# Will this change to a Trainium2 kernel pass its check?

The kernel runs 3 model parts in a row (gemma1b, dsv2, olmo1) on the 8 cores of one Trainium2 chip. It is written with Tile and Bass and kept as a source tree under src/, which a build step joins into one file. The check builds it, runs it in the instruction-level simulator with the race detector on, and compares the outputs with a reference. The source before the change passes.

## The change

~~~diff
--- a/src/common/ffn.py
+++ b/src/common/ffn.py
@@ -1,5 +1,5 @@
 from src.common.consts import ALU
-def lift(nc, s, banks, tiles, depth, gate, up, moving, act_fn, act, hidden, columns, split=0):
+def lift(nc, s, banks, tiles, depth, gate, up, moving, act_fn, act, hidden, columns, split=0, root=None):
     pe, sc, dve = s.pe, s.act, s.dve
     ring, counts, fulls = 3 if split else len(banks), [], {}
     def products(bank, at, w, m, ks):
@@ -22,15 +22,31 @@
                 nc.tensor.wait_ge(dve.sem, counts[i - ring])
             products(bank, 0, gate, m, range(depth))
             fulls[i] = pe.up(products(bank, 256, up, m, range(depth)))
-        nc.scalar.wait_ge(pe.sem, fulls[i])
-        if i >= ring:
-            nc.scalar.wait_ge(dve.sem, counts[i - ring])
-        lit = sc.up(nc.scalar.activation(act(i % ring)[:rows, :columns], bank[:rows, :columns], act_fn))
+        into, got = act(i % ring)[:rows, :columns], bank[:rows, :columns]
+        if root is not None:
+            nc.vector.wait_ge(pe.sem, fulls[i])
+            if i >= ring:
+                nc.vector.wait_ge(dve.sem, counts[i - ring])
+            nc.scalar.wait_ge(dve.sem, dve.up(times_root(nc, into, got, root)))
+        else:
+            nc.scalar.wait_ge(pe.sem, fulls[i])
+            if i >= ring:
+                nc.scalar.wait_ge(dve.sem, counts[i - ring])
+        lit = sc.up(nc.scalar.activation(into, got if root is None else into, act_fn))
         nc.vector.wait_ge(sc.sem, lit)
         counts.append(dve.up(nc.vector.tensor_tensor(hidden(m), act(i % ring)[:rows, :columns], second[:rows, at : at + columns], ALU.mult)))
         if i + ring >= len(tiles) and (not split or len(tiles) <= ring):
             s.free(dve, counts[-1], bank, *[second] * bool(wide))
     return counts
+def times_root(nc, out, gates, root):
+    rows, cores = out.shape[0], root.shape[1]
+    root = root[:rows]
+    if len(out.shape) == 2:
+        split = lambda ap: ap.rearrange("p (c t) -> p c t", c=cores)
+    else:
+        split = lambda ap: ap.rearrange("p i (c t) -> p i c t", c=cores)
+        root = root.unsqueeze(1).to_broadcast([rows, out.shape[1], *root.shape[1:]])
+    return nc.vector.tensor_tensor(split(out), split(gates), root, ALU.mult)
 def lift_waiting(nc, s, tiles, depth, gate, up, moving, place, columns):
     for i in tiles:
         bank, at = place(i)
@@ -38,17 +54,26 @@
             for k in range(depth):
                 last = nc.tensor.matmul(bank[: w(i, k).shape[-1], first : first + columns], w(i, k), moving(k), start=k == 0, stop=k == depth - 1)
     return s.pe.up(last)
-def leave_waiting(nc, s, groups, columns, act_fn, act, hidden):
-    ring, counts = act.shape[1], []
+def leave_waiting(nc, s, groups, columns, act_fn, act, hidden, root):
+    ring, dve, lit, counts = act.shape[1], s.dve, [], []
+    def views(j):
+        bank, tiles, rows = groups[j]
+        got = bank[:rows, : 2 * columns * len(tiles)].rearrange("p (i w c) -> p i w c", i=len(tiles), w=2)
+        return act[:rows, j % ring, : columns * len(tiles)].rearrange("p (i c) -> p i c", i=len(tiles)), got
+    def ready(j):
+        into, got = views(j)
+        if j >= ring:
+            nc.vector.wait_ge(dve.sem, counts[j - ring])
+        nc.scalar.wait_ge(dve.sem, dve.up(times_root(nc, into, got[:, :, 0, :], root)))
+        lit.append(s.act.up(nc.scalar.activation(into, into, act_fn)))
+    ready(0)
     for j, (bank, tiles, rows) in enumerate(groups):
-        n = len(tiles)
-        got = bank[:rows, : 2 * columns * n].rearrange("p (i w c) -> p i w c", i=n, w=2)
-        lit = act[:rows, j % ring, : columns * n].rearrange("p (i c) -> p i c", i=n)
-        if j >= ring:
-            nc.scalar.wait_ge(s.dve.sem, counts[j - ring])
-        nc.vector.wait_ge(s.act.sem, s.act.up(nc.scalar.activation(lit, got[:, :, 0, :], act_fn)))
-        counts.append(s.dve.up(nc.vector.tensor_tensor(hidden(tiles)[:rows], lit, got[:, :, 1, :], ALU.mult)))
-        s.free(s.dve, counts[-1], bank)
+        if j + 1 < len(groups):
+            ready(j + 1)
+        into, got = views(j)
+        nc.vector.wait_ge(s.act.sem, lit[j])
+        counts.append(dve.up(nc.vector.tensor_tensor(hidden(tiles)[:rows], into, got[:, :, 1, :], ALU.mult)))
+        s.free(dve, counts[-1], bank)
 def lower(nc, s, banks, outs, depth, down, hidden, ready, out, columns, view, halves=None, between=None, beside=None, sent=()):
     pe, sc, dve = s.pe, s.act, s.dve
     ring, freed, last_of = len(banks), [], {}
--- a/src/gemma1b/attn_out.py
+++ b/src/gemma1b/attn_out.py
@@ -1,12 +1,14 @@
-from src.common.consts import ALU, GELU, gain
+from src.common.consts import ALU, EPS, GELU, gain
 from src.common import norms
 from src.gemma1b.config import FIRST, HEADS, OWN, SPLIT, TILES, TURN
 def run(env, m):
     nc, lanes, c, b = env.nc, env.lanes, env.c, env.banks
-    uses = [m.ysums0, m.ysums1, c.ident, m.sq, m.xg, m.rs, m.rs2, m.t, m.xt, m.x1, m.x1b, m.h2, m.h2c, c.ones, c.gain, c.eps, *b[4:8]]
+    uses = [m.ysums0, m.ysums1, c.ident, m.sq, m.xg, m.rs, m.root, m.eps2, m.t, m.xt, m.xtg, m.ygg, m.gg, m.x1, m.x1b, m.h2, m.h2c, c.ones, c.gain, c.eps, *b[4:8]]
     with lanes.section("gemma.attn_out", uses) as s:
         s.warm()
         pe, act, dve = s.pe, s.act, s.dve
+        both = dve.up(nc.vector.tensor_tensor(m.gg[:], gain(c, "gemma1b_g_a2"), gain(c, "gemma1b_g_m"), ALU.mult))
+        xtg = dve.up(nc.vector.tensor_tensor(m.xtg[:], m.xt[:], norms.over_tokens(gain(c, "gemma1b_g_m"), OWN), ALU.mult))
         place = b[6][:, : OWN * TILES].rearrange("p (s n t) -> p s n t", s=2, n=TILES)
         for a, z, sums in ((0, SPLIT, m.ysums0), (SPLIT, TILES, m.ysums1)):
             for i in range(2):
@@ -20,28 +22,31 @@
         nc.tensor.wait_ge(act.sem, sq)
         total = pe.up(norms.total(nc, c.ones, b[7][:, :OWN], lambda k: m.sq[:, k, :], TILES))
         nc.vector.wait_ge(act.sem, sq)
-        gains = gain(c, "gemma1b_g_a2").unsqueeze(2).unsqueeze(3).to_broadcast([128, TILES, 2, TURN])
-        yg = dve.up(nc.vector.tensor_tensor(halves(m.xg[:]), y, gains, ALU.mult))
+        nc.vector.wait_ge(dve.sem, xtg)
+        for out, gains in ((m.ygg, m.gg[:]), (m.xg, gain(c, "gemma1b_g_a2"))):
+            yg = dve.up(nc.vector.tensor_tensor(halves(out[:]), y, gains.unsqueeze(2).unsqueeze(3).to_broadcast([128, TILES, 2, TURN]), ALU.mult))
         root = norms.root(nc, s, m.rs[:], b[7][:, :OWN], c.eps[:, 0:1], (pe, total))
         nc.vector.wait_ge(act.sem, root)
         nc.vector.wait_ge(dve.sem, yg)
-        groups, roots, gained = (slice(0, FIRST), slice(FIRST, OWN)), [], []
-        for g, out in zip(groups, (m.x1, m.x1b)):
-            n = g.stop - g.start
-            t = dve.up(nc.vector.tensor_tensor(m.t[:, :, g], m.xg[:, :, g], norms.over_tiles(m.rs[:, g], TILES), ALU.mult))
-            nc.vector.wait_ge(dve.sem, t)
+        groups = slice(0, FIRST), slice(FIRST, OWN)
+        times = lambda ap, g: nc.vector.tensor_tensor(m.t[:, :, g], ap[:, :, g], norms.over_tiles(m.rs[:, g], TILES), ALU.mult)
+        for g, out in zip(groups, (m.h2, m.h2c)):
+            nc.vector.wait_ge(dve.sem, dve.up(times(m.ygg, g)))
+            sent = dve.up(nc.vector.tensor_tensor(out[:], m.xtg[:, :, g], m.t[:, :, g], ALU.add))
+            s.free(dve, sent, out)
+        for g, out, bank in zip(groups, (m.x1, m.x1b), (b[5], b[4])):
+            nc.vector.wait_ge(dve.sem, sent)
+            nc.vector.wait_ge(dve.sem, dve.up(times(m.xg, g)))
             x1 = dve.up(nc.vector.tensor_tensor(out[:], m.xt[:, :, g], m.t[:, :, g], ALU.add))
             nc.scalar.wait_ge(dve.sem, x1)
             sq = act.up(norms.squares(nc, m.sq[:, :, g], out[:]))
-            nc.vector.wait_ge(dve.sem, x1)
-            gained.append(dve.up(nc.vector.tensor_tensor(m.xg[:, :, g], out[:], norms.over_tokens(gain(c, "gemma1b_g_m"), n), ALU.mult)))
             nc.tensor.wait_ge(act.sem, sq)
-            total = pe.up(norms.total(nc, c.ones, b[5][:, g] if g.start == 0 else b[4][:, g], lambda k: m.sq[:, k, g], TILES))
-            roots.append(norms.root(nc, s, m.rs2[:, g], b[5][:, g] if g.start == 0 else b[4][:, g], c.eps[:, 0:1], (pe, total)))
+            total = pe.up(norms.total(nc, c.ones, bank[:, g], lambda k: m.sq[:, k, g], TILES))
+            root = norms.root(nc, s, m.root[:, g], bank[:, g], c.eps[:, 0:1], (pe, total))
+        s.free(act, root, m.root)
         nc.scalar.preload_act_table_set(GELU)
-        for i, out in enumerate((m.h2, m.h2c)):
-            nc.vector.wait_ge(act.sem, roots[i])
-            nc.vector.wait_ge(dve.sem, gained[i])
-            s.free(dve, dve.up(nc.vector.tensor_tensor(out[:], m.xg[:, :, groups[i]], norms.over_tiles(m.rs2[:, groups[i]], TILES), ALU.mult)), out)
-        s.tick(dve)
+        nc.vector.wait_ge(act.sem, root)
+        for g, bank in zip(groups, (b[5], b[4])):
+            dve.up(nc.vector.tensor_scalar(m.eps2[:, g], bank[:, g], EPS[0], EPS[0], ALU.add, ALU.mult))
+        s.tick(act)
 
--- a/src/gemma1b/ffn.py
+++ b/src/gemma1b/ffn.py
@@ -10,10 +10,10 @@
 def _weights(m):
     gate = lambda i, k: m.gate[:, k, AT[i] : AT[i] + ROWS[i]]
     return gate, lambda i, k: m.up0[:, k, AT[i] : AT[i] + ROWS[i]] if k < LATE else m.up1[:, k - LATE, AT[i] : AT[i] + ROWS[i]]
-def _lift(nc, s, m, banks, tiles, hid, moving, columns):
+def _lift(nc, s, m, banks, tiles, hid, moving, columns, root):
     return ffn.lift(
         nc, s, banks, tiles, TILES, *_weights(m), moving,
-        ACT.Gelu_apprx_tanh, lambda i: m.act[:, i, :], lambda i: hid[: ROWS[i], i, :], columns,
+        ACT.Gelu_apprx_tanh, lambda i: m.act[:, i, :], lambda i: hid[: ROWS[i], i, :], columns, root=root,
     )
 def _down(m):
     return lambda n, k: m.down0[: ROWS[k], k, 128 * n : 128 * n + 128] if n < SPLIT else m.down1[: ROWS[k], k, 128 * (n - SPLIT) : 128 * (n - SPLIT) + 128]
@@ -25,11 +25,11 @@
     )
 def first(env, m, more, late):
     nc, b = env.nc, env.banks
-    uses = [m.hall, m.gate, m.up0, m.up1, m.down0, m.down1, m.act, m.hida, m.parta0, m.parta1, *b[:7]]
+    uses = [m.hall, m.roots, m.gate, m.up0, m.up1, m.down0, m.down1, m.act, m.hida, m.parta0, m.parta1, *b[:7]]
     uses += {id(t): t for t in more}.values()
     with env.lanes.section("gemma.ffn", uses) as s:
         s.warm()
-        ready = _lift(nc, s, m, b[0:3], TILES_ROWS, m.hida, lambda k: m.hall[:, :, k, :], 8 * FIRST)
+        ready = _lift(nc, s, m, b[0:3], TILES_ROWS, m.hida, lambda k: m.hall[:, :, k, :], 8 * FIRST, m.roots[:, :, :FIRST])
         out = ffn.in_halves(SPLIT, m.parta0, m.parta1)
         _lower(nc, s, m, b[3:7], range(TILES), m.hida, out, ready, 8 * FIRST, (SPLIT, m.parta0, m.parta1), lambda i: late(s, i))
 def lift_waiting(env, m, *tiles):
@@ -39,8 +39,8 @@
         ffn.lift_waiting(env.nc, s, tiles, TILES, *_weights(m), lambda k: m.hallc[:, :, k, :], place.get, MORE)
 def leave_waiting(env, m):
     groups = [(env.banks[b], tiles, ROWS[tiles[-1]]) for b, tiles in WAIT.items()]
-    with env.lanes.section("gemma.leave", [m.act, m.hidb, *(bank for bank, _, _ in groups)]) as s:
-        ffn.leave_waiting(env.nc, s, groups, MORE, ACT.Gelu_apprx_tanh, m.act, lambda tiles: m.hidb[:, tiles[0] : tiles[-1] + 1, :])
+    with env.lanes.section("gemma.leave", [m.act, m.hidb, m.roots, *(bank for bank, _, _ in groups)]) as s:
+        ffn.leave_waiting(env.nc, s, groups, MORE, ACT.Gelu_apprx_tanh, m.act, lambda tiles: m.hidb[:, tiles[0] : tiles[-1] + 1, :], m.roots[:, :, FIRST:])
 def lower_waiting(env, m):
     banks = [env.banks[i] for i in LOWER_WAIT]
     work = lambda s: ffn.lower_waiting(env.nc, s, range(len(banks) * 4), len(ROWS), _down(m), lambda k: m.hidb[: ROWS[k], k, :], lambda n: (banks[n // 4], MORE * (n % 4)), MORE)
--- a/src/gemma1b/fold.py
+++ b/src/gemma1b/fold.py
@@ -22,10 +22,13 @@
     nc, c, bank = env.nc, env.c, env.banks[6 if second else 5]
     t, sq, yg = _view(m, second)
     x1 = m.x1b if second else m.x1
-    with env.lanes.section("gemma.folded", [m.fold, m.fsq, m.rs2, x1, out, c.ones, c.eps, bank]) as s:
+    eps2 = m.eps2[:, FIRST:] if second else m.eps2[:, :FIRST]
+    with env.lanes.section("gemma.folded", [m.fold, m.fsq, m.rs2, m.eps2, x1, out, c.ident, c.ones, bank]) as s:
         s.warm()
-        total = s.pe.up(norms.total(nc, c.ones, bank[:, :t], lambda k: sq[:, k, :], TILES))
-        root = norms.root(nc, s, m.rs2[:, :t], bank[:, :t], c.eps[:, 0:1], (s.pe, total))
+        nc.tensor.matmul(bank[:, :t], c.ident[:, :], eps2, start=True, stop=False)
+        for k in range(TILES):
+            last = nc.tensor.matmul(bank[:, :t], c.ones[:, :], sq[:, k, :], start=False, stop=k == TILES - 1)
+        root = norms.root(nc, s, m.rs2[:, :t], bank[:, :t], 0.0, (s.pe, s.pe.up(last)))
         nc.vector.wait_ge(s.act.sem, root)
         scaled = s.dve.up(nc.vector.tensor_tensor(yg, yg, norms.over_tiles(m.rs2[:, :t], TILES), ALU.mult))
         nc.vector.wait_ge(s.dve.sem, scaled)
--- a/src/gemma1b/plan.py
+++ b/src/gemma1b/plan.py
@@ -50,6 +50,12 @@
     "x1b": (CONST + 1920, [128, 9, 16], F32),
     "hall": (A + 32800, [128, 8, 9, 32], BF16),
     "hallc": (A + 37408, [128, 8, 9, 16], BF16),
+    "roots": (A + 13280, [128, 8, 48], F32),
+    "eps2": (CONST + 2496, [128, 48], BF16),
+    "root": (A + 14912, [128, 48], F32),
+    "xtg": (A + 20544, [128, 9, 48], F32),
+    "ygg": (A + 22272, [128, 9, 48], F32),
+    "gg": (A + 24000, [128, 9], F32),
     "act": (A, [128, 3, 256], F32),
     "hida": (A + 3072, [128, 7, 256], BF16),
     "hidb": (A + 52096, [128, 7, 128], BF16),
--- a/src/schedule.py
+++ b/src/schedule.py
@@ -58,7 +58,7 @@
     rows = g_entry.own_rows(env.ins, g, pid), g_entry.query_rows(env.ins, g, pid)
     stream.run(([rows[0]], setup.own_angles(env.ins, t, pid), [wv], [rows[1]], [wq], setup.query_angles(env.ins, env.c, t, pid)))
     setup.identity(nc, env.lanes, env.c, t)
-    with Round(tc, [g.kvall[:], g.ysums0[:], g.ysums1[:], g.hall[:], g.hallc[:]]) as r:
+    with Round(tc, [g.kvall[:], g.ysums0[:], g.ysums1[:], g.hall[:], g.hallc[:], g.roots[:]]) as r:
         g_entry.own(env, g, t)
         setup.fill_gains(nc, env.lanes, env.arena, env.c, t)
         setup.fill_own(nc, env.lanes, env.arena, env.c, t)
@@ -77,13 +77,14 @@
         g_mix.run(env, g)
         r.scatter(1, g.yhead0[:])
         r.scatter(2, g.yhead1[:])
-        stream.sent(env.lanes, arrived=[g.ysums0, g.ysums1])
+        stream.sent(env.lanes)
         stream.gate()
         stream.batch(lifts[2])
         g_attn_out.run(env, g)
         r.gather(3, g.h2[:])
+        stream.sent(env.lanes, [g.pause])
         r.gather(4, g.h2c[:])
-        stream.sent(env.lanes, arrived=[g.hall])
+        r.gather(5, g.root[:], "R p t -> S p R t")
         ffn.warm(env, env.banks[7], g.gate, 5)
         setup.fill_rest(nc, env.lanes, env.arena, env.c, t)
 def gemma_ffn(env, g, d):
~~~

## Review

The change adds the tiles roots, eps2, root, xtg, ygg and gg to the plan. At which offsets do the older tiles of src/gemma1b/plan.py lie?

~~~text
$ cat -n src/gemma1b/plan.py | sed -n '1,80p'
1	from src.common.arena import BF16, CONST, F32, WEIGHT as W, WORK as A
2	TABLE = {
3	    "wk0": (W, [128, 4, 256], BF16),
4	    "wk1": (W + 2048, [128, 5, 256], BF16),
5	    "wv": (W + 4608, [128, 9, 256], BF16),
6	    "wq": (W + 9216, [128, 9, 256], BF16),
7	    "wo": (W + 13824, [128, 2, 1152], BF16),
8	    "gate": (W + 22080, [128, 9, 864], BF16),
9	    "up0": (W + 37632, [128, 4, 864], BF16),
10	    "up1": (W + 44544, [128, 5, 864], BF16),
11	    "down0": (W + 53184, [128, 7, 640], BF16),
12	    "down1": (W + 62144, [128, 7, 512], BF16),
13	    "xo": (A, [128, 1152], BF16),
14	    "xt": (A + 2304, [128, 9, 48], F32),
15	    "sq": (A + 4032, [128, 9, 48], BF16),
16	    "xg": (A + 4896, [128, 9, 48], F32),
17	    "rs": (A + 49600, [128, 48], F32),
18	    "kprod": (A + 6624, [128, 4, 48], F32),
19	    "ksq": (A + 7392, [128, 2, 48], BF16),
20	    "krs": (A + 7584, [128, 48], F32),
21	    "kvo": (A + 7776, [128, 4, 48], BF16),
22	    "kvall": (A + 8160, [128, 8, 4, 48], BF16),
23	    "xgo": (A + 11232, [128, 9, 48], BF16),
24	    "xq": (W + 69312, [128, 2, 1152], BF16),
25	    "sqq": (W + 73920, [128, 9, 192], BF16),
26	    "xgq": (A + 20544, [128, 9, 192], BF16),
27	    "vt": (A + 47008, [128, 2, 384], BF16),
28	    "v": (A + 43168, [128, 3, 256], BF16),
29	    "qprod": (A + 15168, [128, 4, 192], F32),
30	    "qsq": (A + 18240, [128, 2, 192], BF16),
31	    "rq": (A + 19008, [128, 2], F32),
32	    "rs2": (A + 19072, [128, 48], F32),
33	    "pause": (W + 79744, [128, 1024], BF16),
34	    "qt": (A + 19776, [128, 2, 192], BF16),
35	    "sm": (A + 20544, [128, 2, 384], F32),
36	    "p": (A + 23616, [128, 2, 384], BF16),
37	    "qraw": (A + 25920, [128, 2, 192], F32),
38	    "kraw": (A + 27456, [128, 2, 48], F32),
39	    "pt": (A + 28224, [128, 3, 192], BF16),
40	    "st": (A + 29376, [128, 16], F32),
41	    "mix": (A + 29440, [128, 2, 192], BF16),
42	    "yhead0": (A + 15168, [128, 8, 5, 24], BF16),
43	    "yhead1": (A + 17088, [128, 8, 4, 24], BF16),
44	    "ysums0": (A + 49792, [128, 8, 5, 24], BF16),
45	    "ysums1": (A + 51712, [128, 8, 4, 24], BF16),
46	    "t": (A + 30208, [128, 9, 48], F32),
47	    "h2": (A + 31936, [128, 9, 32], BF16),
48	    "h2c": (A + 32512, [128, 9, 16], BF16),
49	    "x1": (A + 45280, [128, 9, 32], F32),
50	    "x1b": (CONST + 1920, [128, 9, 16], F32),
51	    "hall": (A + 32800, [128, 8, 9, 32], BF16),
52	    "hallc": (A + 37408, [128, 8, 9, 16], BF16),
53	    "act": (A, [128, 3, 256], F32),
54	    "hida": (A + 3072, [128, 7, 256], BF16),
55	    "hidb": (A + 52096, [128, 7, 128], BF16),
56	    "parta0": (A + 6912, [128, 8, 5, 32], BF16),
57	    "parta1": (A + 9472, [128, 8, 4, 32], BF16),
58	    "partb": (A, [128, 8, 9, 16], BF16),
59	    "sumsa0": (A + 20544, [128, 8, 5, 32], BF16),
60	    "sumsa1": (A + 23104, [128, 8, 4, 32], BF16),
61	    "sumsb": (A + 49792, [128, 8, 9, 16], BF16),
62	    "fold": (A + 11520, [128, 9, 32], F32),
63	    "fsq": (A + 12672, [128, 9, 32], BF16),
64	    "nat": (A + 20736, [128, 1152], BF16),
65	}
~~~

The change edits the stage order in src/schedule.py, dropping two arrival lists. What does the schedule run before, between and after the edited lines?

~~~text
$ cat -n src/schedule.py | sed -n '1,80p'
1	import src.dsv2.attn_out as d_attn_out
2	import src.dsv2.ffn as d_ffn
3	import src.dsv2.fold as d_fold
4	import src.dsv2.keys as d_keys
5	import src.dsv2.latent as d_latent
6	import src.dsv2.layer as d_layer
7	import src.dsv2.mix as d_mix
8	import src.dsv2.output as d_output
9	import src.dsv2.plan as d_plan
10	import src.dsv2.queries as d_queries
11	import src.dsv2.scores as d_scores
12	import src.gemma1b.attn_out as g_attn_out
13	import src.gemma1b.entry as g_entry
14	import src.gemma1b.ffn as g_ffn
15	import src.gemma1b.fold as g_fold
16	import src.gemma1b.keys as g_keys
17	import src.gemma1b.layer as g_layer
18	import src.gemma1b.mix as g_mix
19	import src.gemma1b.output as g_output
20	import src.gemma1b.plan as g_plan
21	import src.gemma1b.queries as g_queries
22	import src.gemma1b.scores as g_scores
23	import src.olmo1.cache as o_cache
24	import src.olmo1.entry as o_entry
25	import src.olmo1.layer as o_layer
26	import src.olmo1.mix as o_mix
27	import src.olmo1.output as o_output
28	import src.olmo1.plan as o_plan
29	import src.olmo1.scores as o_scores
30	import src.olmo1.token as o_token
31	from src.common import ffn, setup
32	from src.common.consts import GELU, LOG_EXP, SILU
33	from src.common.env import Env
34	from src.common.exchange import Round, on_rank0
35	from src.dsv2.config import FOLDED, GEMMA_TILES, OWN, SPLIT
36	def run(tc, ins, outs, stack):
37	    env = Env(tc, ins, stack)
38	    nc = env.nc
39	    g = env.arena.lay("gemma", g_plan.TABLE)
40	    d = env.arena.lay("dsv2", d_plan.TABLE)
41	    o = env.arena.lay("olmo", o_plan.TABLE)
42	    t = setup.place(nc, env.arena)
43	    with tc.manual_schedule():
44	        gemma_attention(env, g, d, t)
45	        gemma_ffn(env, g, d)
46	        dsv2_attention(env, d, g, o)
47	        dsv2_out(env, d, g, o)
48	        dsv2_ffn(env, d, g, o)
49	        tail(env, g, d, o, outs)
50	def gemma_attention(env, g, d, t):
51	    nc, tc, stream = env.nc, env.tc, env.stream
52	    wk0, wk1, wq, wv, wo = g_layer.attention_loads(env, g)
53	    nc.scalar.preload_act_table_set(LOG_EXP)
54	    pid = nc.sync.partition_id()
55	    norm, *gains = setup.first_gains(env.ins, t)
56	    for loads in ([norm], [wk0], [wk1], gains):
57	        stream.batch(*loads, queue=nc.scalar)
58	    rows = g_entry.own_rows(env.ins, g, pid), g_entry.query_rows(env.ins, g, pid)
59	    stream.run(([rows[0]], setup.own_angles(env.ins, t, pid), [wv], [rows[1]], [wq], setup.query_angles(env.ins, env.c, t, pid)))
60	    setup.identity(nc, env.lanes, env.c, t)
61	    with Round(tc, [g.kvall[:], g.ysums0[:], g.ysums1[:], g.hall[:], g.hallc[:]]) as r:
62	        g_entry.own(env, g, t)
63	        setup.fill_gains(nc, env.lanes, env.arena, env.c, t)
64	        setup.fill_own(nc, env.lanes, env.arena, env.c, t)
65	        g_keys.run(env, g, t)
66	        r.gather(0, g.kvo[:])
67	        stream.sent(env.lanes)
68	        stream.gate()
69	        lifts = g_layer.lift_loads(env, g)
70	        stream.run(([wo], [lifts[0]], [lifts[1]]))
71	        setup.fill_queries(nc, env.lanes, env.arena, env.c, t)
72	        setup.mask(nc, env.lanes, env.c, t)
73	        g_queries.run(env, g)
74	        g_entry.residual(env, g)
75	        g_scores.run(env, g)
76	        setup.load_rest(nc, env.ins, env.c, t)
77	        g_mix.run(env, g)
78	        r.scatter(1, g.yhead0[:])
79	        r.scatter(2, g.yhead1[:])
80	        stream.sent(env.lanes, arrived=[g.ysums0, g.ysums1])
~~~

By src/gemma1b/plan.py roots takes A+13280 to A+14816, root A+14912 to A+15104, eps2 CONST+2496 to CONST+2592, just after x1b; xtg and ygg lie over sm, p. What follows line 80 of src/schedule.py?

~~~text
$ cat -n src/schedule.py | sed -n '80,150p'
80	        stream.sent(env.lanes, arrived=[g.ysums0, g.ysums1])
81	        stream.gate()
82	        stream.batch(lifts[2])
83	        g_attn_out.run(env, g)
84	        r.gather(3, g.h2[:])
85	        r.gather(4, g.h2c[:])
86	        stream.sent(env.lanes, arrived=[g.hall])
87	        ffn.warm(env, env.banks[7], g.gate, 5)
88	        setup.fill_rest(nc, env.lanes, env.arena, env.c, t)
89	def gemma_ffn(env, g, d):
90	    stream = env.stream
91	    stream.gate()
92	    down0, down1 = g_layer.lower_loads(env, g)
93	    more = d_layer.attention_loads(env, d)
94	    stream.run((down0, down1, [more["w_q"]], [more["w_kv"]], [more["w_lift"]], more["w_o"]))
95	    d_ffn.prepare(env, d.gate0, d.gate1, d.up0)
96	    d_keys.prepare(env, d)
97	    tensors, queries = d_layer.fold(env, d)
98	    def late(s, i):
99	        if i == 3:
100	            env.nc.scalar.preload_act_table_set(LOG_EXP)
101	        elif i > 4:
102	            queries(s, [i - 5])
103	    g_ffn.first(env, g, tensors, late)
104	def dsv2_attention(env, d, g, o):
105	    nc, tc, stream = env.nc, env.tc, env.stream
106	    lifts = d_layer.lift_loads(env, d)
107	    with Round(tc, [g.sumsa0[:], g.sumsa1[:], d.yall[:], d.latall[:]]) as r:
108	        r.scatter(0, g.parta0[:])
109	        r.scatter(1, g.parta1[:])
110	        stream.sent(env.lanes)
111	        stream.gate()
112	        stream.batch(lifts[0])
113	        g_ffn.lift_waiting(env, g, 0, 1, 2)
114	        g_fold.start(env, g, 0)
115	        g_fold.start(env, g, 1)
116	        g_fold.finish(env, g, False, d.y0a)
117	        g_ffn.lift_waiting(env, g, 3)
118	        r.gather(2, d.y0a[:])
119	        tensors, queries = d_layer.fold(env, d)
120	        d_latent.run(env, d, (tensors, lambda s: queries(s, range(FOLDED, GEMMA_TILES))))
121	        r.gather(3, d.lat[:])
122	        stream.sent(env.lanes)
123	        stream.gate()
124	        stream.run([load] for load in lifts[1:3])
125	        g_ffn.lift_waiting(env, g, 4, 5, 6)
126	        nc.scalar.preload_act_table_set(GELU)
127	        g_ffn.leave_waiting(env, g)
128	        d_ffn.prepare(env, d.up1)
129	        d_ffn.prepare_lower(env, d)
130	        stream.batch(lifts[3])
131	        nc.scalar.preload_act_table_set(LOG_EXP)
132	        d_queries.squares(env, d)
133	        d_queries.products(env, d)
134	        d_queries.turn(env, d)
135	        d_keys.rotary(env, d)
136	        d_keys.run(env, d)
137	    env.nc.gpsimd.tensor_copy(env.c.y0t[:, :, :OWN], d.y0a[:])
138	    d_scores.run(env, d, g_ffn.lower_waiting(env, g))
139	def dsv2_out(env, d, g, o):
140	    stream = env.stream
141	    with Round(env.tc, [d.sumsx[:], d.sums0[:], d.sums1[:], d.hall2a[:], d.hall2b[:], g.sumsb[:]]) as r:
142	        d_mix.start(env, d)
143	        r.scatter(0, d.partx[:])
144	        d_mix.products(env, d, 0)
145	        r.scatter(1, d.part0[:])
146	        d_mix.products(env, d, 1)
147	        r.scatter(2, d.part1[:])
148	        d_attn_out.run(env, d, False)
149	        r.gather(3, d.h2a[:])
150	        g_ffn.leave_lower(env, g)
~~~

The gather gets a pattern argument and two sent calls lose their arrivals. How do Round.gather and the receive wait work in src/common/exchange.py?

~~~text
$ cat -n src/common/exchange.py | sed -n '1,50p'
1	from concourse import mybir
2	from concourse.libnrt import get_dma_mask_from_physical, logical_to_physical_core_id, PhysicalAddress
3	CHIP = [list(range(8))]
4	class Round:
5	    OPEN = 3
6	    def __init__(self, tc, into):
7	        self.tc, self.into, self.open = tc, into, []
8	    def __enter__(self):
9	        self.ctx = self.tc.collective(replica_groups=CHIP, shared_outs=self.into, sems=2 * len(self.into))
10	        self.cc = self.ctx.__enter__()
11	        return self
12	    def __exit__(self, *exc):
13	        if exc[0] is None:
14	            self._end(0)
15	        return self.ctx.__exit__(*exc)
16	    def _end(self, but):
17	        while len(self.open) > but:
18	            sem, mine = self.open.pop(0)
19	            self.cc.wait_inc(sem, self.tc.nc.gpsimd.remote_dma_broadcast_local_sem_inc, acquire_for_writing=[mine], block_collective=True)
20	    def _send(self, i, mine, **how):
21	        self._end(self.OPEN)
22	        ended = self.cc.sems[len(self.into) + i]
23	        count = self.cc.remote_dma_broadcast_einops(self.into[i], mine, remote_sem=self.cc.sems[i], local_sem=ended, **how)
24	        self.open.append((ended, mine))
25	        self.cc.wait_inc(self.cc.sems[i], count, acquire=[self.into[i]])
26	    def gather(self, i, mine, pattern="R p n t -> S p R n t"):
27	        self._send(i, mine, repeat=pattern)
28	    def scatter(self, i, mine, pattern="R p S n t -> S p R n t"):
29	        self._send(i, mine, rearrange=pattern)
30	    def last_send(self):
31	        return self.cc.last_trigger
32	    def to_rank0(self, i, mine, place):
33	        tc, cc, every = self.tc, self.cc, self.into[i]
34	        for arm in tc.SwitchCoreId(engines=[mybir.EngineType.Pool], n=128):
35	            rank = arm.logical % 8
36	            if rank:
37	                pid, rid, mask = _route(arm, 0)
38	                cc.remote_dma(place(rank), mine, remote_sem=cc.sems[i], pid=pid, routing_id=rid, dma_engine_mask=mask)
39	            else:
40	                phys = [logical_to_physical_core_id(arm.logical + r, arm.node_id_4) for r in range(8)]
41	                total = sum(get_dma_mask_from_physical(p, phys[0]).bit_count() for p in phys[1:])
42	                cc.wait_inc(cc.sems[i], total, acquire=[every])
43	def _route(arm, rank):
44	    phys = logical_to_physical_core_id(arm.logical - arm.logical % 8 + rank, arm.node_id_4)
45	    to = PhysicalAddress.from_phys(phys, node_id=arm.node_id_4)
46	    return to.pnc, to.rid, get_dma_mask_from_physical(int(arm) % 128, phys)
47	def on_rank0(tc, body):
48	    for arm in tc.SwitchCoreId(engines=[mybir.EngineType.SP], n=128):
49	        if arm.logical % 8 == 0:
50	            body()
~~~

The call stream.sent gets g.pause as a positional argument in one place and loses arrived in another. What does sent wait for in src/common/stream.py?

~~~text
$ cat -n src/common/stream.py | sed -n '1,38p'
1	class Stream:
2	    DEPTH = 8
3	    def __init__(self, tc):
4	        self.tc, self.turn = tc, 0
5	        self.sems = [tc.alloc_semaphore(f"stream{i}") for i in range(self.DEPTH)]
6	        self.left, self.ticks, self.need = tc.alloc_semaphore("left"), 0, 0
7	    def sent(self, lanes, pause=(), arrived=()):
8	        pool = self.tc.nc.gpsimd
9	        if arrived:
10	            pool.keepalive_nop([pool.lower_ap(t[:]) for t in arrived])
11	        with lanes.section("sent", list(pause[:1])) as s:
12	            s.pool.up(self.tc.nc.gpsimd.nop())
13	            for t in pause:
14	                self.tc.nc.gpsimd.wait_ge(s.pool.sem, s.pool.n)
15	                s.pool.up(self.tc.nc.gpsimd.memset(t[:], 0.0))
16	            self.tc.nc.gpsimd.nop().then_inc(self.left, 1)
17	        self.ticks += 1
18	    def gate(self):
19	        self.need = self.ticks
20	    def batch(self, *loads, queue=None):
21	        queue = queue or self.tc.nc.sync
22	        sem = self.sems[self.turn % self.DEPTH]
23	        loads = list(loads)
24	        tensors = list({id(load[0]): load[0] for load in loads}.values())
25	        with self.tc.tile_critical(name=f"load{self.turn}", done={(sem, 16 * len(loads)): [t[:] for t in tensors]}):
26	            if self.need:
27	                queue.wait_ge(self.left, self.need)
28	                self.need = 0
29	            for tensor, source, *dst in loads:
30	                queue.dma_start(dst[0] if dst else tensor[:], source).then_inc(sem, 16)
31	        self.turn += 1
32	    def run(self, batches):
33	        for loads in batches:
34	            self.batch(*loads)
35	def pieces(tensor, source, cuts, dst=None):
36	    dst = tensor[:] if dst is None else dst
37	    edges = [0, *cuts, source.shape[1]]
38	    return [(tensor, source[:, a:z, :], dst[:, a:z, :]) for a, z in zip(edges, edges[1:])]
~~~

The fold's epsilon term eps2 now comes from the bank totals and EPS[0], and a product of two gains goes into gg. What do EPS and gain hold in src/common/consts.py?

~~~text
$ cat -n src/common/consts.py | sed -n '1,37p'
1	import math
2	from concourse import mybir
3	from src.common.arena import BF16, CONST, F32
4	ALU, ACT = mybir.AluOpType, mybir.ActivationFunctionType
5	FAR = -1e30
6	D1, D2 = math.sqrt(1152.0), math.sqrt(2048.0)
7	GAINS = {
8	    "gemma1b_g_a": (0, 9, 1.0, 1.0), "gemma1b_g_a2": (9, 9, 1.0, D1), "gemma1b_g_m": (18, 9, 1.0, D1), "gemma1b_g_m2": (27, 9, 1.0, D1),
9	    "gemma1b_g_kn": (36, 2, 0.0, 16.0), "gemma1b_g_qn": (38, 2, 0.0, 1.0),
10	    "dsv2_g_a": (40, 16, 0.0, 1.0), "dsv2_g_m": (56, 16, 0.0, D2), "dsv2_g_c": (72, 4, 0.0, math.sqrt(512.0)), "olmo1_g_a": (76, 16, 0.0, D2),
11	}
12	LATER = 40
13	ROWS = 94
14	TABLE = {
15	    "ident": (CONST, [128, 128], BF16),
16	    "ones": (CONST + 256, [128, 128], BF16),
17	    "ident32": (CONST + 512, [128, 128], F32),
18	    "turn32": (CONST + 1024, [128, 128], BF16),
19	    "turn64": (CONST + 1280, [128, 128], BF16),
20	    "gain": (CONST + 1536, [128, ROWS], F32),
21	    "mask1": (CONST + 1920, [128, 2, 384], BF16),
22	    "mask2": (CONST + 3456, [128, 2, 256], BF16),
23	    "cos2": (CONST + 4480, [128, 256], BF16),
24	    "sin2": (CONST + 4992, [128, 256], BF16),
25	    "pos": (CONST + 5504, [128, 6], F32),
26	    "eps": (CONST + 7424, [128, 6], F32),
27	    "ones32": (CONST + 7456, [128, 1], F32),
28	    "weights2": (CONST + 7488, [128, 2], BF16),
29	    "cs1": (CONST + 5536, [128, 2, 48], BF16),
30	    "csq": (CONST + 5728, [128, 2, 192], BF16),
31	    "y0t": (CONST + 6528, [128, 9, 48], BF16),
32	}
33	EPS = [1152 * 1e-6, 256 * 1e-12, 2048 * 1e-6, 512 * 1e-12, 1e-6]
34	LOG_EXP, GELU, SILU = "natural_log_exp_and_others", "gelu_apprx_tanh_and_others", "silu_and_others"
35	def gain(c, name):
36	    first, rows, _, _ = GAINS[name]
37	    return c.gain[:, first : first + rows]
~~~

The fold now passes 0.0 as epsilon to norms.root and loads epsilon through the PE. What do norms.root and norms.total compute?

~~~text
$ cat -n src/common/norms.py | sed -n '1,17p'
1	from src.common.consts import ACT
2	def squares(nc, out, src):
3	    return nc.scalar.activation(out, src, ACT.Square)
4	def total(nc, ones, bank, sq, tiles):
5	    for k in range(tiles):
6	        last = nc.tensor.matmul(bank, ones[:, :], sq(k), start=k == 0, stop=k == tiles - 1)
7	    return last
8	def root(nc, s, out, bank, bias, ready, scale=1.0):
9	    line, count = ready
10	    nc.scalar.wait_ge(line.sem, count)
11	    log = s.act.up(nc.scalar.activation(out, bank, ACT.Ln, bias=bias, scale=scale))
12	    nc.scalar.wait_ge(s.act.sem, log)
13	    return s.act.up(nc.scalar.activation(out, out, ACT.Exp, scale=-0.5))
14	def over_tiles(ap, tiles):
15	    return ap.unsqueeze(1).to_broadcast([ap.shape[0], tiles, ap.shape[1]])
16	def over_tokens(ap, tokens):
17	    return ap.unsqueeze(2).to_broadcast([ap.shape[0], ap.shape[1], tokens])
~~~

The fold's eps2 term is a matmul with the identity. What else do the lines of src/gemma1b/fold.py compute before and after it?

~~~text
$ cat -n src/gemma1b/fold.py | sed -n '1,34p'
1	from src.common import ffn, norms
2	from src.common.consts import ALU, gain
3	from src.gemma1b.config import FIRST, OWN, SPLIT, TILES
4	PARTS = ((0, SPLIT), (SPLIT, TILES))
5	def _view(m, second):
6	    a, z = (FIRST, OWN) if second else (0, FIRST)
7	    return z - a, m.fsq[:, :, : z - a], m.fold[:, :, : z - a]
8	def start(env, m, part=None):
9	    nc, c, second = env.nc, env.c, part is None
10	    t, sq, yg = _view(m, second)
11	    (a, z), sums, bank = ((0, TILES), m.sumsb, env.banks[7]) if second else (PARTS[part], (m.sumsa0, m.sumsa1)[part], env.banks[7 - part])
12	    with env.lanes.section("gemma.fold", [sums, m.fold, m.fsq, c.ident, c.gain, bank]) as s:
13	        s.warm()
14	        full = ffn.fold(nc, s.pe, c.ident, bank[:, : (z - a) * t], lambda r: sums[:, r, :, :])
15	        y = bank[:, : (z - a) * t].rearrange("p (n t) -> p n t", n=z - a)
16	        nc.scalar.wait_ge(s.pe.sem, full)
17	        got = s.act.up(norms.squares(nc, sq[:, a:z, :], y))
18	        s.free(s.act, got, m.fsq)
19	        nc.vector.wait_ge(s.act.sem, got)
20	        s.dve.up(nc.vector.tensor_tensor(yg[:, a:z, :], y, norms.over_tokens(gain(c, "gemma1b_g_m2")[:, a:z], t), ALU.mult))
21	def finish(env, m, second, out):
22	    nc, c, bank = env.nc, env.c, env.banks[6 if second else 5]
23	    t, sq, yg = _view(m, second)
24	    x1 = m.x1b if second else m.x1
25	    with env.lanes.section("gemma.folded", [m.fold, m.fsq, m.rs2, x1, out, c.ones, c.eps, bank]) as s:
26	        s.warm()
27	        total = s.pe.up(norms.total(nc, c.ones, bank[:, :t], lambda k: sq[:, k, :], TILES))
28	        root = norms.root(nc, s, m.rs2[:, :t], bank[:, :t], c.eps[:, 0:1], (s.pe, total))
29	        nc.vector.wait_ge(s.act.sem, root)
30	        scaled = s.dve.up(nc.vector.tensor_tensor(yg, yg, norms.over_tiles(m.rs2[:, :t], TILES), ALU.mult))
31	        nc.vector.wait_ge(s.dve.sem, scaled)
32	        dst = out[:, :, FIRST:] if out is c.y0t else out[:]
33	        s.free(s.dve, s.dve.up(nc.vector.tensor_tensor(dst, yg, x1[:], ALU.add)), out)
34	        s.tick(s.dve)
~~~

The dsv2 plan may lay tiles over the bytes of the new gemma tiles. Which dsv2 tiles lie at A+13280 to A+15104, at A+20544 to A+24036 and at W+79744?

~~~text
$ cat -n src/dsv2/plan.py | sed -n '1,70p'
1	from src.common.arena import BF16, CONST, F32, WEIGHT as W, WORK as A
2	TABLE = {
3	    "wkv": (W + 69312, [128, 16, 576], BF16),
4	    "wq": (W + 87744, [128, 16, 384], BF16),
5	    "wqr": (W + 100032, [128, 9, 128], BF16),
6	    "lift": (W + 104128, [128, 4, 512], BF16),
7	    "wo": (W + 108224, [128, 2, 2048], BF16),
8	    "gate0": (W + 116480, [128, 5568], BF16),
9	    "gate1": (W + 127616, [128, 5568], BF16),
10	    "up0": (W, [128, 5568], BF16),
11	    "up1": (W + 11136, [128, 5568], BF16),
12	    "down0": (W + 22272, [128, 6, 1024], BF16),
13	    "down1": (W + 34560, [128, 6, 1024], BF16),
14	    "wtmp": (A + 39712, [128, 2, 384], F32),
15	    "y0a": (CONST + 5536, [128, 9, 32], BF16),
16	    "yall": (W + 138752, [128, 8, 9, 32], BF16),
17	    "sqall": (W + 143360, [128, 9, 256], BF16),
18	    "rsq": (A + 53952, [128, 2], F32),
19	    "yg": (A + 25152, [128, 16, 32], BF16),
20	    "xga": (A + 13280, [128, 16, 6], F32),
21	    "xgb": (A + 13664, [128, 16, 26], F32),
22	    "sq": (A + 15328, [128, 9, 32], BF16),
23	    "sqa": (A + 15328, [128, 16, 6], BF16),
24	    "sqb": (A + 15520, [128, 16, 26], BF16),
25	    "lv": (A + 13280, [128, 4, 256], BF16),
26	    "rs": (A + 17376, [128, 32], F32),
27	    "lat": (A + 17504, [128, 5, 32], BF16),
28	    "latg": (A + 17824, [128, 4, 32], F32),
29	    "lsq": (A + 18336, [128, 4, 32], BF16),
30	    "lrs": (A + 18592, [128, 32], F32),
31	    "mixa": (A + 18720, [128, 2, 48], BF16),
32	    "mixb": (A + 18912, [128, 2, 208], BF16),
33	    "latall": (A + 29920, [128, 8, 5, 32], BF16),
34	    "q": (A + 32480, [128, 3, 256], BF16),
35	    "kn": (A + 34016, [128, 2, 256], BF16),
36	    "kr": (A + 16352, [128, 2, 256], BF16),
37	    "v": (A + 36064, [128, 2, 256], BF16),
38	    "t": (A + 47008, [128, 2, 256], F32),
39	    "kt": (A + 20736, [128, 2, 256], F32),
40	    "sm": (W + 146944, [128, 4, 256], F32),
41	    "st": (A + 53888, [128, 16], F32),
42	    "p": (W + 138752, [128, 4, 256], BF16),
43	    "pt": (W + 144896, [128, 2, 2, 256], BF16),
44	    "partx": (A + 37088, [128, 8, 16, 6], BF16),
45	    "part0": (A + 38624, [128, 8, 8, 26], BF16),
46	    "part1": (A + 41952, [128, 8, 8, 26], BF16),
47	    "sumsx": (A + 22848, [128, 8, 16, 6], BF16),
48	    "sums0": (A + 24384, [128, 8, 8, 26], BF16),
49	    "sums1": (A + 27712, [128, 8, 8, 26], BF16),
50	    "x1": (A + 32480, [128, 16, 32], F32),
51	    "h2a": (A + 16352, [128, 16, 6], BF16),
52	    "h2b": (A + 16544, [128, 16, 26], BF16),
53	    "hall2a": (A + 3328, [128, 8, 16, 6], BF16),
54	    "hall2b": (A + 4864, [128, 8, 16, 26], BF16),
55	    "ha": (A + 17504, [128, 16, 48], BF16),
56	    "hb0": (A + 37088, [128, 8, 208], BF16),
57	    "hb1": (A + 40416, [128, 8, 208], BF16),
58	    "act": (A + 34560, [128, 3, 208], F32),
59	    "hida": (A + 19744, [128, 6, 48], BF16),
60	    "hidb": (A, [128, 6, 208], BF16),
61	    "parta": (A + 23232, [128, 8, 16, 6], BF16),
62	    "sumsa": (A + 24768, [128, 8, 16, 6], BF16),
63	    "partb0": (A + 37920, [128, 8, 8, 26], BF16),
64	    "partb1": (A + 41248, [128, 8, 8, 26], BF16),
65	    "sumsb0": (A + 44576, [128, 8, 8, 26], BF16),
66	    "sumsb1": (A + 47904, [128, 8, 8, 26], BF16),
67	    "y1t": (A + 51232, [128, 16, 32], BF16),
68	    "nat0": (A + 23232, [128, 1024], BF16),
69	    "nat1": (A + 20736, [128, 1024], BF16),
70	}
~~~

dsv2 tile lv takes A+13280 to A+15328, over both roots and root, and xga starts there too; wkv covers pause. The lift function's bank ring and its waits decide whether its own call to times_root is ordered. What does src/common/ffn.py do on both paths?

~~~text
$ cat -n src/common/ffn.py | sed -n '1,75p'
1	from src.common.consts import ALU
2	def lift(nc, s, banks, tiles, depth, gate, up, moving, act_fn, act, hidden, columns, split=0):
3	    pe, sc, dve = s.pe, s.act, s.dve
4	    ring, counts, fulls = 3 if split else len(banks), [], {}
5	    def products(bank, at, w, m, ks):
6	        for k in ks:
7	            last = nc.tensor.matmul(bank[: w(m, k).shape[-1], at : at + columns], w(m, k), moving(k), start=k == 0, stop=k == depth - 1)
8	        return last
9	    if split:
10	        for ks in (range(split), range(split, depth)):
11	            for i, (m, _) in enumerate(tiles[:ring]):
12	                products(banks[2 * i], 0, gate, m, ks)
13	                last = products(banks[2 * i + 1], 0, up, m, ks)
14	                if ks[-1] == depth - 1:
15	                    fulls[i] = pe.up(last)
16	    for i, (m, rows) in enumerate(tiles):
17	        wide = split and i < ring
18	        bank, second = (banks[2 * i], banks[2 * i + 1]) if wide else (banks[i % ring],) * 2
19	        at = 0 if wide else 256
20	        if not wide:
21	            if i >= ring:
22	                nc.tensor.wait_ge(dve.sem, counts[i - ring])
23	            products(bank, 0, gate, m, range(depth))
24	            fulls[i] = pe.up(products(bank, 256, up, m, range(depth)))
25	        nc.scalar.wait_ge(pe.sem, fulls[i])
26	        if i >= ring:
27	            nc.scalar.wait_ge(dve.sem, counts[i - ring])
28	        lit = sc.up(nc.scalar.activation(act(i % ring)[:rows, :columns], bank[:rows, :columns], act_fn))
29	        nc.vector.wait_ge(sc.sem, lit)
30	        counts.append(dve.up(nc.vector.tensor_tensor(hidden(m), act(i % ring)[:rows, :columns], second[:rows, at : at + columns], ALU.mult)))
31	        if i + ring >= len(tiles) and (not split or len(tiles) <= ring):
32	            s.free(dve, counts[-1], bank, *[second] * bool(wide))
33	    return counts
34	def lift_waiting(nc, s, tiles, depth, gate, up, moving, place, columns):
35	    for i in tiles:
36	        bank, at = place(i)
37	        for w, first in ((gate, at), (up, at + columns)):
38	            for k in range(depth):
39	                last = nc.tensor.matmul(bank[: w(i, k).shape[-1], first : first + columns], w(i, k), moving(k), start=k == 0, stop=k == depth - 1)
40	    return s.pe.up(last)
41	def leave_waiting(nc, s, groups, columns, act_fn, act, hidden):
42	    ring, counts = act.shape[1], []
43	    for j, (bank, tiles, rows) in enumerate(groups):
44	        n = len(tiles)
45	        got = bank[:rows, : 2 * columns * n].rearrange("p (i w c) -> p i w c", i=n, w=2)
46	        lit = act[:rows, j % ring, : columns * n].rearrange("p (i c) -> p i c", i=n)
47	        if j >= ring:
48	            nc.scalar.wait_ge(s.dve.sem, counts[j - ring])
49	        nc.vector.wait_ge(s.act.sem, s.act.up(nc.scalar.activation(lit, got[:, :, 0, :], act_fn)))
50	        counts.append(s.dve.up(nc.vector.tensor_tensor(hidden(tiles)[:rows], lit, got[:, :, 1, :], ALU.mult)))
51	        s.free(s.dve, counts[-1], bank)
52	def lower(nc, s, banks, outs, depth, down, hidden, ready, out, columns, view, halves=None, between=None, beside=None, sent=()):
53	    pe, sc, dve = s.pe, s.act, s.dve
54	    ring, freed, last_of = len(banks), [], {}
55	    def product(i, n, k):
56	        last = nc.tensor.matmul(banks[i % ring][:, :columns], down(n, k), hidden(k), start=k == 0, stop=k == depth - 1)
57	        full = pe.up(last) if k == depth - 1 else None
58	        if beside:
59	            next(beside, None)
60	        return full
61	    early = outs[: ring - 1] if ready else ()
62	    for i, n in enumerate(early):
63	        for k in range(depth - 1):
64	            if i == 0:
65	                nc.tensor.wait_ge(dve.sem, ready[min(max(k, 2), depth - 2)])
66	            product(i, n, k)
67	    for i, n in enumerate(outs):
68	        if i >= ring:
69	            line, count = freed[i - ring]
70	            nc.tensor.wait_ge(line.sem, count)
71	        if i == 0 and ready:
72	            nc.tensor.wait_ge(dve.sem, ready[depth - 1])
73	        for k in range(depth - 1 if i < len(early) else 0, depth):
74	            full = product(i, n, k)
75	        bank = banks[i % ring]
~~~

src/dsv2/keys.py has a prepare function reached at schedule line 96, before leave_waiting. Does it write over roots, and what orders the lv copy?

~~~text
$ cat -n src/dsv2/keys.py | sed -n '1,37p'
1	from src.common.consts import ALU
2	from src.dsv2.config import LATENT_TILES as L
3	def rotary(env, m):
4	    nc, c, b = env.nc, env.c, env.banks
5	    with env.lanes.section("dsv2.rotary", [m.latall, m.lv, m.kr, m.kt, c.turn32, c.cos2, c.sin2, b[1]]) as s:
6	        pe, dve, pool = s.pe, s.dve, s.pool
7	        raw = m.latall[:, :, L, :]
8	        swapped = pe.up(nc.tensor.matmul(b[1][:, :256], c.turn32[:, :], raw, start=True, stop=True))
9	        wide, order = (lambda ap: ap.rearrange("p (c j) -> p c j", c=8)), (lambda ap: ap.rearrange("p (j c) -> p c j", c=8))
10	        with_cos = pool.up(nc.gpsimd.tensor_tensor(wide(m.kt[:, 0, :]), raw, order(c.cos2[:]), ALU.mult))
11	        s.free(pool, pool.up(nc.gpsimd.tensor_copy(m.lv[:].rearrange("p k (c j) -> p c k j", c=8), m.latall[:, :, :L, :])), m.lv)
12	        nc.vector.wait_ge(pe.sem, swapped)
13	        t = dve.up(nc.vector.tensor_tensor(wide(m.kt[:, 1, :]), wide(b[1][:, :256]), order(c.sin2[:]), ALU.mult))
14	        nc.vector.wait_ge(dve.sem, t)
15	        nc.vector.wait_ge(pool.sem, with_cos)
16	        for h in range(2):
17	            rows = slice(64 * h, 64 * h + 64)
18	            dve.up(nc.vector.tensor_tensor(m.kr[rows, h, :], m.kt[rows, 0, :], m.kt[rows, 1, :], ALU.add))
19	def prepare(env, m):
20	    env.nc.gpsimd.memset(m.kr[:], 0.0)
21	def run(env, m):
22	    nc, b = env.nc, [env.banks[i] for i in (2, 4, 5, 6)]
23	    with env.lanes.section("dsv2.keys", [m.latall, m.lv, m.lift, m.kn, m.v, *b]) as s:
24	        pe, act = s.pe, s.act
25	        for h in range(2):
26	            for k in range(L):
27	                last = nc.tensor.matmul(b[h][:, :256], m.lift[:, k, 256 * h : 256 * h + 128], m.latall[:, :, k, :], start=k == 0, stop=k == L - 1)
28	            full = pe.up(last)
29	            nc.scalar.wait_ge(pe.sem, full)
30	            act.up(nc.scalar.copy(m.kn[:, h, :], b[h][:, :256]))
31	        for i in range(2):
32	            for k in range(L):
33	                w = m.lift[:, k, :].rearrange("p (h e) -> p h e", h=2)[:, :, 128:256]
34	                last = nc.tensor.matmul(b[2 + i][:, :256], m.lv[:, k, 128 * i : 128 * i + 128], w, start=k == 0, stop=k == L - 1)
35	            full = pe.up(last)
36	            nc.scalar.wait_ge(pe.sem, full)
37	            act.up(nc.scalar.copy(m.v[:, i, :], b[2 + i][:, :256]))
~~~

lv is written on the pool in src/dsv2/keys.py line 11, reached from schedule line 135, after leave_waiting at 127; prepare writes kr at A+16352, above root's end. The first round now takes twelve semaphores instead of ten. Which rounds with how many semaphores stand in src/?

~~~text
$ grep -rnE 'Round\(|TileContext\(|collective_sem|num_.*sems|collective\(' src
src/schedule.py:61:    with Round(tc, [g.kvall[:], g.ysums0[:], g.ysums1[:], g.hall[:], g.hallc[:]]) as r:
src/schedule.py:107:    with Round(tc, [g.sumsa0[:], g.sumsa1[:], d.yall[:], d.latall[:]]) as r:
src/schedule.py:141:    with Round(env.tc, [d.sumsx[:], d.sums0[:], d.sums1[:], d.hall2a[:], d.hall2b[:], g.sumsb[:]]) as r:
src/schedule.py:177:    with Round(tc, into) as r:
src/common/exchange.py:9:        self.ctx = self.tc.collective(replica_groups=CHIP, shared_outs=self.into, sems=2 * len(self.into))
~~~

The printed sources show rounds in src/schedule.py at lines 61, 107, 141 and 177; the ring size and the code guarding slot reuse were not shown and stay open. What does the check on the changed kernel return?

## Verdict

1. The change sends h2 unnormalised and gathers root (F32) as a sixth transfer. Gate products take root before GELU; up products do not, so the output is scaled by 1/root. The fold adds eps2 = (sum + EPS0)*EPS0, which is EPS0/root squared, so its norm cancels the scale. Columns agree: hall and roots both run core, then token.
2. Memory: roots A+13280 to A+14816 and root A+14912 to A+15104 lie above fsq (end A+13248) and below yhead0 (A+15168). dsv2 lv covers both, but src/dsv2/keys.py line 11 writes it from schedule line 135, after leave_waiting at 127. eps2 lies in mask1 behind x1b, after the scores stage. xtg, ygg and gg lie over sm and p, whose stages precede.
3. The pause memset precedes w_kv, which covers those bytes; likely Tile orders the overlap.
4. Waits: times_root waits for PE and for counts[i - ring]; ACT waits for it; the multiply waits for ACT. In leave_waiting, ready(3) needs counts[0], appended at j = 0. m.t is rewritten only after sent; eps2 follows root, hence both totals.
5. The dropped arrivals were a pool keepalive; readers name ysums and hall in uses. Each send first ends older ones until three are open, then adds its own.
6. Open: twelve collective slots instead of ten, whose reuse code was not read, and the einops encoding of F32. The round at line 141 already takes twelve. This weighs most, and likely holds.

Forecast: passes.

## The check

~~~text
tile_stack_gemma1b_dsv2_olmo1.py: 48 modules, 2081 lines
Relative error of output 0 in the simulator: 5.162e-03
Relative error of output 1 in the simulator: 6.762e-03
Relative error of output 2 in the simulator: 7.605e-03
1 passed
~~~

## What the pass rests on

The check passed with relative errors of 5.162e-03, 6.762e-03 and 7.605e-03. The scalar wait in ready of leave_waiting in src/common/ffn.py joins the new vector product to the activation that reads it. Does the check fail without that wait, and under which name?

In ready of leave_waiting the vector engine writes gate times root into a slot of m.act, and the scalar engine then applies GELU in place on the same bytes. The removed scalar wait on dve.sem orders that write before the read. Both accesses lie in one section, so the waits at its entry do not order them against each other. Without it the activation can read the slot before the product lands. The slot was last written through m.act in g_ffn.first, so the fault should be a data race, not an uninitialized read.

~~~diff
--- a/src/common/ffn.py
+++ b/src/common/ffn.py
@@ -64,7 +64,7 @@
         into, got = views(j)
         if j >= ring:
             nc.vector.wait_ge(dve.sem, counts[j - ring])
-        nc.scalar.wait_ge(dve.sem, dve.up(times_root(nc, into, got[:, :, 0, :], root)))
+        dve.up(times_root(nc, into, got[:, :, 0, :], root))
         lit.append(s.act.up(nc.scalar.activation(into, into, act_fn)))
     ready(0)
     for j, (bank, tiles, rows) in enumerate(groups):
~~~

The build succeeds. The simulator stops with RaceCondition on gemma_act, between the vector tensor_tensor of times_root and the scalar GELU activation called in ready of leave_waiting. No deadlock and no semaphore race is expected.

~~~text
tile_stack_gemma1b_dsv2_olmo1.py: 48 modules, 2081 lines
E   concourse.bass_interp.WorkerRaceCondition: Worker process crashed during simulation: 1 (exit code 1), 2 (exit code 1), 3 (exit code 1), 4 (exit code 1), 5 (exit code 1), 6 (exit code 1), 7 (exit code 1), 8 (exit code 1)
E   Worker 1 raised bass_rust.RaceCondition: Single-core race (core 0)
E   READ(timed_kernel/gemma_act_167) without proper synchronization with prior op WRITE(timed_kernel/gemma_act_167) which is DVE instruction #137, but this READ is only synchronized with DVE instructions through #133.
E   Prior Instruction I-1596 : DVE TensorTensor wait:S[lane_pe3]>=14 out=[dt.float32@timed_kernel/gemma_act_167_set:[[768, 128], [1, 256]]] in=[dt.float32@bank0_set:[[512, 128], [256, 2], [1, 128]], dt.float32@timed_kernel/gemma_roots_161_set+32:[[384, 128], [0, 2], [48, 8], [1, 16]]] op=AluOpType.mult  update:S[lane_dve3]++1 layer=timed_kernel
E   Current Instruction I-1597 : ACT Activation out=[dt.float32@timed_kernel/gemma_act_167_set:[[768, 128], [1, 256]]] in=[dt.float32@timed_kernel/gemma_act_167_set:[[768, 128], [1, 256]], 0, 1, 0] func=ActivationFunctionType.Gelu_apprx_tanh  update:S[lane_act3]++1 layer=timed_kernel
E   Prior WRITE AP: PhysicalAccessPattern(ap=[[768, 128], [1, 256]], offset=0, dtype=dt.float32, dynamic_ap_info=None, memref='timed_kernel/gemma_act_167', memsetref='timed_kernel/gemma_act_167_set', shape_register=None, bass_ap=None)
E   Current READ AP: PhysicalAccessPattern(ap=[[768, 128], [1, 256]], offset=0, dtype=dt.float32, dynamic_ap_info=None, memref='timed_kernel/gemma_act_167', memsetref='timed_kernel/gemma_act_167_set', shape_register=None, bass_ap=None)
E   Shadow view of prior WRITE:636
E   Shadow view of current READ:636
E   Prior Instruction Traceback:
E     File "test_sim_stack_gemma1b_dsv2_olmo1.py", line 1161, in test_tile_stack_gemma1b_dsv2_olmo1
E       _rtest()
E     File "test_sim_stack_gemma1b_dsv2_olmo1.py", line 867, in test_tile_stack_gemma1b_dsv2_olmo1
E       _ret = tile_stack_gemma1b_dsv2_olmo1_kernel(tc, ins, outs)
E     File "src/main.py:17, in tile_stack_gemma1b_dsv2_olmo1_kernel
E       schedule__run(tc, {name: ap for name, ap in ins.items()}, outs, stack)
E     File "src/schedule.py:46, in schedule__run
E       schedule__dsv2_attention(env, d, g, o)
E     File "src/schedule.py:128, in schedule__dsv2_attention
E       gemma1b_ffn__leave_waiting(env, g)
E     File "src/gemma1b/ffn.py:43, in gemma1b_ffn__leave_waiting
E       common_ffn__leave_waiting(env.nc, s, groups, gemma1b_ffn__MORE, common_consts__ACT.Gelu_apprx_tanh, m.act, lambda tiles: m.hidb[:, tiles[0] : tiles[-1] + 1, :], m.roots[:, :, gemma1b_config__FIRST:])
E     File "src/common/ffn.py:69, in common_ffn__leave_waiting
E       ready(0)
E     File "src/common/ffn.py:67, in ready
E       dve.up(common_ffn__times_root(nc, into, got[:, :, 0, :], root))
E     File "src/common/ffn.py:49, in common_ffn__times_root
E       return nc.vector.tensor_tensor(split(out), split(gates), root, common_consts__ALU.mult)
E     File "src/common/order.py:23, in call
E       ins = op(*args, **kwargs)
E   Current Instruction Traceback:
E     File "test_sim_stack_gemma1b_dsv2_olmo1.py", line 1161, in test_tile_stack_gemma1b_dsv2_olmo1
E       _rtest()
E     File "test_sim_stack_gemma1b_dsv2_olmo1.py", line 867, in test_tile_stack_gemma1b_dsv2_olmo1
E       _ret = tile_stack_gemma1b_dsv2_olmo1_kernel(tc, ins, outs)
E     File "src/main.py:17, in tile_stack_gemma1b_dsv2_olmo1_kernel
E       schedule__run(tc, {name: ap for name, ap in ins.items()}, outs, stack)
E     File "src/schedule.py:46, in schedule__run
E       schedule__dsv2_attention(env, d, g, o)
E     File "src/schedule.py:128, in schedule__dsv2_attention
...
E     File "src/common/order.py:23, in call
E       ins = op(*args, **kwargs)
E   caused by RuntimeError: in instruction I-1597: OpDebugInfo(OpDebugInfoData { op_name: None, tensorizer_id: None, filename: Some("tile_stack_gemma1b_dsv2_olmo1.py"), lineno: Some(87), bass_funcname: Some("common_order__Engine.__getattr__.<locals>.call"), kernel_name: Some("test_tile_stack_gemma1b_dsv2_olmo1:timed_kernel"), 
E   (The other workers' errors are in this exception's `raised`, and on stderr.)
1 failed
~~~

## Why

In the changed `leave_waiting` of src/common/ffn.py, the vector engine writes gate times root into a slot of m.act, and the scalar engine applies GELU there in place after a wait on dve.sem. The changed kernel passed with that wait. With it removed in `ready`, all eight workers crashed, and worker 1 reported RaceCondition: the read of gemma_act followed a write by DVE instruction 137 but was synchronized only through 133. This bears out that one handoff. The runs do not isolate the placement of roots, root and eps2, the dropped arrivals, the pause memset or the twelve collective semaphores. To carry away: in `leave_waiting`, a read of an m.act slot just written by the other engine held with a wait on the writer's count, and the vector-to-scalar read raced without it.

Read before the verdict: src/gemma1b/plan.py:1-80, src/schedule.py:1-80, src/schedule.py:80-150, src/common/exchange.py:1-50, src/common/stream.py:1-38, src/common/consts.py:1-37, src/common/norms.py:1-17, src/gemma1b/fold.py:1-34, src/dsv2/plan.py:1-70, src/common/ffn.py:1-75, src/dsv2/keys.py:1-37.
